# Will this change to a Trainium2 kernel pass its check?

The kernel runs 3 model parts in a row (gptneo, difft, gpt2xl) on the 8 cores of one Trainium2 chip. It is written with Tile and Bass and kept as a source tree under src/, which a build step joins into one file. The check builds it, runs it in the instruction-level simulator with the race detector on, and compares the outputs with a reference. The source before the change passes.

## The change

~~~diff
--- a/src/common/consts.py
+++ b/src/common/consts.py
@@ -12,7 +12,8 @@
     nc.gpsimd.affine_select(out=far[:], in_=far[:], pattern=[[1, 128]], compare_op=ALU.is_ge, fill=NEG, base=-1, channel_multiplier=-1)
     ones = pool.new("c.ones", [128, 128], F32)
     nc.vector.memset(ones[:], 1.0)
+    nc.vector.memset(pool.new("c.eps", [128, 1], F32)[:], ctx.eps)
     ones16 = pool.new("c.ones16", [128, 128], BF16)
     nc.vector.memset(ones16[:], 1.0)
-BUFFERS = {"c.ident": 256, "c.causal": 256, "c.far": 256, "c.ones": 512, "c.ones16": 256}
+BUFFERS = {"c.ident": 256, "c.causal": 256, "c.far": 256, "c.ones": 512, "c.eps": 4, "c.ones16": 256}
 
--- a/src/common/ctx.py
+++ b/src/common/ctx.py
@@ -7,7 +7,7 @@
     def __init__(self, tc, ins, outs):
         self.tc, self.nc, self.ins, self.outs = tc, tc.nc, ins, outs
         self.pid = tc.nc.partition_id()
-        self.turn = 0
+        self.turn, self.act_set, self.eps = 0, None, 1e-5
         self.ex = {}
     def open(self, stack, buffers, order, plans):
         tc, self.plans = self.tc, plans
--- a/src/common/norm.py
+++ b/src/common/norm.py
@@ -16,10 +16,8 @@
     full, rest = divmod(count, 128)
     k1 = full + bool(rest) if k1 is None else k1
     return [(128, slice(k0, min(k1, full)))] + ([(rest, slice(full, full + 1))] if rest and k1 > full else [])
-def rsqrt_of(ctx, sums, count, eps, n):
-    v = ctx.small.tile([128, n], F32, name="var", tag="var", bufs=2)
-    ctx.nc.vector.tensor_scalar(out=v[:], in0=sums, scalar1=1.0 / count, scalar2=eps, op0=ALU.mult, op1=ALU.add)
-    return rsqrt(ctx, v[:])
+def rsqrt_of(ctx, sums, count, eps):
+    return rsqrt(ctx, sums, eps, 1.0 / count)
 def mean_of(ctx, x16, count, n, plus=None):
     mean = ctx.small.tile([128, n], F32, name="mean", tag="mean", bufs=2)
     sums = column_sums(ctx, x16, count, n)
@@ -39,7 +37,7 @@
     for p, ks in parts(count):
         nc.scalar.activation(out=sq[0:p, ks, :], in_=c[0:p, ks, :], func=ACTF.Square)
     yield True
-    r = rsqrt_of(ctx, column_sums(ctx, sq, count, n), count, eps, n)
+    r = rsqrt_of(ctx, column_sums(ctx, sq, count, n), count, eps)
     scaled = ctx.sums.tile([128, k, n], F32, name="scaled", tag="scaled")
     for piece in range(out.pieces):
         k0, k1 = out.span(piece)
--- a/src/common/rsqrt.py
+++ b/src/common/rsqrt.py
@@ -1,17 +1,15 @@
-from concourse import mybir
-from src.common.types import ALU, F32
-MAGIC = 0x5F1FFFF9
-STEPS = ((0.703952253, 0.703952253 * 2.38924456), (0.5, 1.5))
-def rsqrt(ctx, v, name="rsqrt"):
-    nc, (p, n) = ctx.nc, v.shape
+from src.common.types import ACTF, F32
+LN_EXP = "natural_log_exp_and_others"
+def use_ln_exp(ctx):
+    if ctx.act_set != LN_EXP:
+        ctx.nc.scalar.preload_act_table_set(LN_EXP)
+        ctx.act_set = LN_EXP
+def rsqrt(ctx, v, eps, scale=1.0, name="rsqrt"):
+    p, n = v.shape
+    use_ln_exp(ctx)
     y = ctx.small.tile([128, n], F32, name=name, tag=name, bufs=2)[0:p, :]
-    t = ctx.small.tile([128, n], F32, name=name + "_t", tag=name + "_t", bufs=2)[0:p, :]
-    bits = t.bitcast(mybir.dt.int32)
-    nc.vector.tensor_scalar(out=bits, in0=v.bitcast(mybir.dt.int32), scalar1=1, scalar2=None, op0=ALU.logical_shift_right)
-    nc.vector.tensor_scalar(out=y.bitcast(mybir.dt.int32), in0=bits, scalar1=-1, scalar2=MAGIC, op0=ALU.mult, op1=ALU.add)
-    for slope, top in STEPS:
-        nc.vector.tensor_tensor(out=t, in0=y, in1=y, op=ALU.mult)
-        nc.vector.scalar_tensor_tensor(out=t, in0=t, scalar=-slope, in1=v, op0=ALU.mult, op1=ALU.mult)
-        nc.vector.scalar_tensor_tensor(out=y, in0=t, scalar=top, in1=y, op0=ALU.add, op1=ALU.mult)
+    ctx.nc.scalar.activation(out=y, in_=v, func=ACTF.Ln, bias=ctx.arena["c.eps"][0:p, :], scale=scale)
+    assert eps == ctx.eps
+    ctx.nc.scalar.activation(out=y, in_=y, func=ACTF.Exp, scale=-0.5)
     return y
 
--- a/src/common/softmax.py
+++ b/src/common/softmax.py
@@ -1,8 +1,10 @@
+from src.common.rsqrt import use_ln_exp
 from src.common.types import ACTF, ALU, AXIS, BF16
 def exp_rows(ctx, scores, name="exps", width=512):
     nc, (rows, n) = ctx.nc, scores.shape
     top, total = ctx.tiny("row_max"), ctx.tiny("row_sum")
     nc.vector.tensor_reduce(out=top[0:rows, :], in_=scores, axis=AXIS.X, op=ALU.max, negate=True)
+    use_ln_exp(ctx)
     e = ctx.work.tile([128, width], BF16, name=name, tag=name, bufs=4)
     nc.scalar.activation(out=e[0:rows, 0:n], in_=scores, func=ACTF.Exp, bias=top[0:rows, :], scale=1.0, accum_out=total[0:rows, :])
     inv = ctx.tiny("row_inv")
--- a/src/common/stream.py
+++ b/src/common/stream.py
@@ -6,15 +6,15 @@
         self.behind = None
     def gate(self, arrival):
         self.behind = arrival
-    def load(self, tile, pieces):
+    def load(self, tile, pieces, queues=None):
         tc, sem = self.ctx.tc, self.sems[self.next % RING]
         self.next += 1
         with tc.tile_critical(name=f"load_{self.next}", done={(sem, 16 * len(pieces)): [tile[:]]}):
             if self.behind:
                 self.ctx.nc.sync.wait_ge(*self.behind)
                 self.behind = None
-            for out, in_ in pieces:
-                self.ctx.nc.sync.dma_start(out=out, in_=in_).then_inc(sem, 16)
+            for n, (out, in_) in enumerate(pieces):
+                (queues[n % len(queues)] if queues else self.ctx.nc.sync).dma_start(out=out, in_=in_).then_inc(sem, 16)
 class Panels:
     def __init__(self, ctx, name, rows, cols, per, dtype, part=128):
         self.per, self.rows, self.part, self.cols = per, rows, part, cols
--- a/src/common/vectors.py
+++ b/src/common/vectors.py
@@ -5,7 +5,8 @@
         rows = sum(-(-v.shape[0] // 128) for _, v in vectors)
         assert rows <= 128
         stage = self.stage = ctx.arena.new(f"{name}.rows", [128, 128], BF16)
-        nc.gpsimd.memset(stage[:], 0.0)
+        if any(v.shape[0] % 128 for _, v in vectors):
+            nc.gpsimd.memset(stage[:], 0.0)
         row = 0
         for key, v in vectors:
             full, rest = divmod(v.shape[0], 128)
--- a/src/difft/attn.py
+++ b/src/difft/attn.py
@@ -31,7 +31,7 @@
             nc.tensor.matmul(m, lhsT=turned[u][:, j, :], rhs=v[:, j, :], start=j == 0, stop=j == keys - 1)
         sq, total = ctx.work.tile([128, VE], BF16, name="mix_sq", tag="mix_sq", bufs=1), ctx.tiny("mix_ss")
         nc.scalar.activation(out=sq[:], in_=m, func=ACTF.Square, accum_out=total[:])
-        r = rsqrt_of(ctx, total[:], VE, EPS, 1)
+        r = rsqrt_of(ctx, total[:], VE, EPS)
         nc.vector.tensor_scalar_mul(out=r, in0=r, scalar1=OUT_SCALE)
         mixed[u] = ctx.work.tile([128, 2, E], BF16, name="mixn", tag="mixn")
         nc.vector.scalar_tensor_tensor(out=mixed[u][:].rearrange("p h e -> p (h e)"), in0=m, scalar=r, in1=a["d.gh"][:], op0=ALU.mult, op1=ALU.mult)
--- a/src/difft/ffn.py
+++ b/src/difft/ffn.py
@@ -10,6 +10,7 @@
         f, is_up = m
         if not is_up:
             gates[f] = ctx.work.tile([128, 384], F32, name="silu", tag="silu")
+            ctx.act_set = None
             ctx.nc.scalar.activation(out=gates[f][:, 0:n], in_=bank, func=ACTF.Silu)
         else:
             ctx.nc.vector.tensor_tensor(out=hid[:, f, :], in0=bank, in1=gates[f][:, 0:n], op=ALU.mult)
--- a/src/difft/load.py
+++ b/src/difft/load.py
@@ -1,3 +1,4 @@
+from src.common.rsqrt import use_ln_exp
 from src.common.stream import Panels
 from src.common.types import ACTF, ALU, AXIS, BF16, F32
 from src.common.vectors import Columns
@@ -32,6 +33,7 @@
     pairs = lam[:].rearrange("p (m two) e -> p m two e", two=2)
     nc.vector.tensor_tensor(out=prod[:], in0=pairs[:, :, 0, :], in1=pairs[:, :, 1, :], op=ALU.mult)
     nc.vector.tensor_reduce(out=dots[:], in_=prod[:], axis=AXIS.X, op=ALU.add)
+    use_ln_exp(ctx)
     nc.scalar.activation(out=dots[:], in_=dots[:], func=ACTF.Exp)
     cut = arena.new("d.cut", [128, 1], F32)
     nc.vector.tensor_tensor(out=cut[:], in0=dots[:, 0:1], in1=dots[:, 1:2], op=ALU.subtract)
--- a/src/gpt2xl/config.py
+++ b/src/gpt2xl/config.py
@@ -14,8 +14,8 @@
     "x.cols": (91 * 4, "g.qa", "end"),
     "x.cols.rows": (256, "load", "g.qa"),
     "x.mask": (4, "load", "x.a"),
-    "x.raw": (RAW * STAGE * 512, "g.ob", "g.fa"),
-    "x.kT": (2 * B * PITCH * 2, "g.fa", "x.a"),
+    "x.raw": (RAW * STAGE * 512, "load", "g.ob"),
+    "x.kT": (2 * B * PITCH * 2, "g.qb", "x.a"),
     "x.v": (B * 256 * 2, "d.fa", "x.a"),
     "x.qz": (6 * ZPITCH * 2, "d.fa", "x.a"),
     "x.x3": (SLOTS * 2, "d.qb", "x.a"),
--- a/src/gpt2xl/ffn.py
+++ b/src/gpt2xl/ffn.py
@@ -9,6 +9,7 @@
     hid, w, outs = a.new("x.hid", [128, KF, B], BF16), ctx.xw["up"], blocks(HID)
     def done(f, bank):
         n = bank.shape[0]
+        ctx.act_set = None
         ctx.nc.scalar.activation(out=hid[0:n, f, :], in_=bank, func=ACTF.Gelu_apprx_tanh, bias=ctx.x("b_up", f)[0:n, :], scale=1.0)
     width = dict(outs)
     yield from weights_still(ctx, outs, range(KD), lambda k, f: w(k)[:, f * 128 : f * 128 + width[f]], sequences(ctx.ex["x.h1"]), B, done)
--- a/src/gpt2xl/load.py
+++ b/src/gpt2xl/load.py
@@ -47,7 +47,7 @@
                 _past(ctx, raw, "gpt2xl_k_past", b + RAW * STAGE)
             yield True
 def values(ctx):
-    ctx.nc.gpsimd.memset(ctx.arena.new("x.qz", [128, 2, 3, ZPITCH], BF16)[:], 0.0)
+    ctx.nc.vector.memset(ctx.arena.new("x.qz", [128, 2, 3, ZPITCH], BF16)[:], 0.0)
     ctx.xv = []
     for b in range(0, B, STAGE):
         ctx.xv.append(ctx.arena.piece("x.v", b * 512, [128, STAGE, 4, 64], BF16))
--- a/src/gpt2xl/oproj.py
+++ b/src/gpt2xl/oproj.py
@@ -7,7 +7,7 @@
     nc, count = ctx.nc, 0
     sums = ctx.ex[name]
     send = sums.parts[0]
-    nc.gpsimd.memset(send[:], 0.0)
+    nc.vector.memset(send[:], 0.0)
     for part in (range(0, 10), range(10, KD)):
         bank = ctx.mm()
         view = bank[:, 0 : len(part) * B].rearrange("p (d b) -> p d b", b=B)
--- a/src/gptneo/ffn.py
+++ b/src/gptneo/ffn.py
@@ -6,6 +6,7 @@
     n = tokens(c)
     hid = ctx.arena.new(f"g.hid.{c}", [128, KF, n], BF16)
     def done(f, bank):
+        ctx.act_set = None
         ctx.nc.scalar.activation(out=hid[:, f, :], in_=bank, func=ACTF.Gelu_apprx_tanh, bias=ctx.g("b_up", f), scale=1.0)
     yield from weights_still(ctx, [(f, 128) for f in range(KF)], range(KD), lambda k, f: ctx.gw["up"](k)[:, f * 128 : (f + 1) * 128], ctx.ex[f"g.h1.{c}"], n, done, lead=3, pieces=2)
 def down(ctx, c):
--- a/src/gptneo/load.py
+++ b/src/gptneo/load.py
@@ -7,7 +7,7 @@
 def rows(ctx):
     own = ctx.arena.new("g.own", [80, D], BF16)
     x = ctx.ins["gptneo_x"].rearrange("(g r i) d -> g r i d", g=5, r=8)
-    ctx.stream.load(own, [(own[g * 16 : g * 16 + 16, :], x[g, ctx.mine(1, 1), :, :].rearrange("r i d -> (r i) d")) for g in range(5)])
+    ctx.stream.load(own, [(own[g * 16 : g * 16 + 16, :], x[g, ctx.mine(1, 1), :, :].rearrange("r i d -> (r i) d")) for g in range(5)], (ctx.nc.sync, ctx.nc.scalar))
 def _panels(ctx, name, rows, cols, per, src):
     w = ctx.gw[name] = Panels(ctx, f"g.w{name}", rows, cols, per, BF16)
     w.load(ctx.stream, [(slice(0, cols), ctx.ins[src])])
@@ -16,8 +16,8 @@
     for n in ("k", "q", "v"):
         _panels(ctx, n, D, HEADS * E, 8, f"gptneo_w_{n}")
 def weights2(ctx):
-    ctx.stream.gate(ctx.ex["g.h0.b"].exchange.arrived[1])
     _panels(ctx, "o", HEADS * E, D, 2, "gptneo_w_o")
+def weights3(ctx):
     _panels(ctx, "up", D, HID, 4, "gptneo_w_up")
     _panels(ctx, "dn", HID, D, 2, "gptneo_w_down")
 def columns(ctx):
--- a/src/gptneo/qkv.py
+++ b/src/gptneo/qkv.py
@@ -8,12 +8,12 @@
 def layer_norm(ctx):
     nc, a = ctx.nc, ctx.arena
     x, xn = a["g.own"], a.new("g.xn", [80, D], BF16)
-    stats, mv, var = (t[0:80, :] for t in (ctx.tiny("bn", 24), ctx.tiny("mv", 2), ctx.tiny("ln_var")))
+    stats, mv = (t[0:80, :] for t in (ctx.tiny("bn", 24), ctx.tiny("mv", 2)))
     for j in range(4):
         nc.vector.bn_stats(out=stats[:, 6 * j : 6 * j + 6], in_=x[:, 512 * j : 512 * j + 512])
     nc.vector.bn_aggr(out=mv, in_=stats.rearrange("p (j s) -> p j s", j=4))
-    nc.vector.tensor_scalar_add(out=var, in0=mv[:, 1:2], scalar1=EPS)
-    nc.vector.tensor_scalar(out=xn[:], in0=x[:], scalar1=mv[:, 0:1], scalar2=rsqrt(ctx, var), op0=ALU.subtract, op1=ALU.mult)
+    nc.vector.tensor_scalar(out=xn[:], in0=x[:], scalar1=mv[:, 0:1], scalar2=rsqrt(ctx, mv[:, 1:2], EPS), op0=ALU.subtract, op1=ALU.mult)
+    ctx.g1.turn()
     banks = [turn(ctx, [xn[:, (k + j) * 128 : (k + j + 1) * 128] for j in range(8)], 80, 128) for k in range(0, KD, 8)]
     for c in CHUNKS:
         n, s0 = slots(c), CHUNKS[c][0] * OWN
--- a/src/schedule.py
+++ b/src/schedule.py
@@ -9,13 +9,14 @@
     g_load.rows(c)
     consts.make(c)
     g_load.columns(c)
+    g_qkv.layer_norm(c)
+    g_load.weights1(c)
     g_load.more_columns(c)
     d_load.small(c)
-    c.g1.turn()
-    g_qkv.layer_norm(c)
-    g_load.weights1(c)
     x_load.small(c)
+    c.stream.gate(c.ex["g.h0.b"].exchange.arrived[1])
     g_load.weights2(c)
+    x_load.first_keys(c)
 def prepare(c):
     c.g.turn()
     yield True
@@ -27,19 +28,19 @@
 def g_qa(c):
     weave(g_qkv.qkv(c, "a"), (prepare(c), 4, 1))
 def g_qb(c):
-    weave(g_qkv.qkv(c, "b"), (chain(g_attn.attention(c, "a"), g_oproj.project(c, "a")), 1, 1))
+    weave(g_qkv.qkv(c, "b"), (chain(g_attn.attention(c, "a"), g_oproj.project(c, "a")), 1, 0.8), (x_load.keys(c), 2, 1.3))
+    g_load.weights3(c)
 def g_ob(c):
-    x_load.first_keys(c)
-    weave(g_attn.attention(c, "b"), (g_oproj.middle(c, "a"), 3, 1.5))
+    weave(g_attn.attention(c, "b"), (g_oproj.middle(c, "a"), 1, 1.5))
     run(g_oproj.project(c, "b"))
 def g_fa(c):
-    weave(chain(g_ffn.up(c, "a"), g_ffn.down(c, "a")), (x_load.keys(c), 1, 2.4), (g_oproj.middle(c, "b"), 7, 2.5), (g_finish.sums(c, "a"), 25, 4))
+    weave(chain(g_ffn.up(c, "a"), g_ffn.down(c, "a")), (g_oproj.middle(c, "b"), 7, 2.5), (g_finish.sums(c, "a"), 25, 4))
 def g_ub(c):
     d_load.weights1(c)
     weave(g_ffn.up(c, "b"), (g_finish.finish(c, "a"), 5, 1), (d_qkv.qkv(c, "a"), 11, 1.5))
 def g_db(c):
     d_load.weights2(c)
-    weave(g_ffn.down(c, "b"), (chain(d_attn.attention(c, "a"), d_oproj.project(c, "a")), 1, 1.2), (g_finish.sums(c, "b"), 9, 4), (d_oproj.middle(c, "a"), 15, 1))
+    weave(g_ffn.down(c, "b"), (chain(d_attn.attention(c, "a"), d_oproj.project(c, "a")), 1, 1.2), (d_oproj.middle(c, "a"), 14, 1), (g_finish.sums(c, "b"), 9, 4))
 def d_fa(c):
     x_load.values(c)
     weave(chain(d_ffn.up(c, "a"), d_ffn.down(c, "a")), (g_finish.finish(c, "b"), 1, 3))
~~~

## Review

The diff makes the memset of the staging tile in src/common/vectors.py conditional on a vector length that is not a multiple of 128. This read of the whole file is to show which rows of that tile are loaded, which are later read, and what transposes them.

~~~text
$ cat -n src/common/vectors.py | sed -n '1,45p'
1	from src.common.types import BF16, F32
2	class Columns:
3	    def __init__(self, ctx, name, vectors, queue):
4	        nc, self.at, self.ctx, self.name = ctx.nc, {}, ctx, name
5	        rows = sum(-(-v.shape[0] // 128) for _, v in vectors)
6	        assert rows <= 128
7	        stage = self.stage = ctx.arena.new(f"{name}.rows", [128, 128], BF16)
8	        nc.gpsimd.memset(stage[:], 0.0)
9	        row = 0
10	        for key, v in vectors:
11	            full, rest = divmod(v.shape[0], 128)
12	            if full:
13	                queue.dma_start(out=stage[row : row + full, :], in_=v[0 : full * 128].rearrange("(r c) -> r c", c=128))
14	            if rest:
15	                queue.dma_start(out=stage[row + full : row + full + 1, 0:rest], in_=v[full * 128 : full * 128 + rest].rearrange("(r c) -> r c", r=1))
16	            self.at[key] = (row, full + bool(rest))
17	            row += full + bool(rest)
18	        self.rows = rows
19	    def turn(self):
20	        ctx, rows = self.ctx, self.rows
21	        bank = ctx.tp()
22	        ctx.nc.tensor.transpose(bank[:, 0:rows], self.stage[0:rows, :], ctx.arena["c.ident"][0:rows, 0:rows])
23	        self.tile = ctx.arena.new(self.name, [128, rows], F32)
24	        ctx.nc.vector.tensor_copy(out=self.tile[:], in_=bank[:, 0:rows])
25	    def __call__(self, key, k=None):
26	        row, n = self.at[key]
27	        return self.tile[:, row : row + n] if k is None else self.tile[:, row + k : row + k + 1]
~~~

In src/common/vectors.py the transpose at line 22 reads rows 0 to rows of the stage, and lines 12-15 load each of those rows, in full where the length divides by 128. The diff also moves ctx.g1.turn() into layer_norm in src/gptneo/qkv.py; which tiles and banks stand around that call, and in which order?

~~~text
$ cat -n src/gptneo/qkv.py | sed -n '1,60p'
1	from src.common.evac import evac
2	from src.common.matmul import weights_still
3	from src.common.norm import spread
4	from src.common.rsqrt import rsqrt
5	from src.common.transpose import turn
6	from src.common.types import ALU, BF16, F32
7	from src.gptneo.config import CHUNKS, D, E, EPS, HEADS, KD, OWN, SCALE, T, slots, tokens
8	def layer_norm(ctx):
9	    nc, a = ctx.nc, ctx.arena
10	    x, xn = a["g.own"], a.new("g.xn", [80, D], BF16)
11	    stats, mv, var = (t[0:80, :] for t in (ctx.tiny("bn", 24), ctx.tiny("mv", 2), ctx.tiny("ln_var")))
12	    for j in range(4):
13	        nc.vector.bn_stats(out=stats[:, 6 * j : 6 * j + 6], in_=x[:, 512 * j : 512 * j + 512])
14	    nc.vector.bn_aggr(out=mv, in_=stats.rearrange("p (j s) -> p j s", j=4))
15	    nc.vector.tensor_scalar_add(out=var, in0=mv[:, 1:2], scalar1=EPS)
16	    nc.vector.tensor_scalar(out=xn[:], in0=x[:], scalar1=mv[:, 0:1], scalar2=rsqrt(ctx, var), op0=ALU.subtract, op1=ALU.mult)
17	    banks = [turn(ctx, [xn[:, (k + j) * 128 : (k + j + 1) * 128] for j in range(8)], 80, 128) for k in range(0, KD, 8)]
18	    for c in CHUNKS:
19	        n, s0 = slots(c), CHUNKS[c][0] * OWN
20	        for piece, bank in enumerate(banks):
21	            k, part = 8 * piece, ctx.sums.tile([128, 8, n], F32, name="ln_part", tag="centred")
22	            nc.vector.tensor_tensor(out=part[:], in0=bank[:, :, s0 : s0 + n], in1=spread(ctx.g1("g_a")[:, k : k + 8], n), op=ALU.mult)
23	            nc.vector.tensor_tensor(out=ctx.ex[f"g.h0.{c}"].own(piece)[:], in0=part[:], in1=spread(ctx.g1("b_a")[:, k : k + 8], n), op=ALU.add)
24	            ctx.ex[f"g.h0.{c}"].send(piece)
25	def qkv(ctx, c):
26	    a, n, g = ctx.arena, tokens(c), len(CHUNKS[c])
27	    t0 = CHUNKS[c][0] * 128
28	    if c == "a":
29	        a.new("g.kT", [128, HEADS, T], BF16)
30	        a.new("g.v", [128, 5, HEADS * E], BF16)
31	    qT = a.new(f"g.qT.{c}", [128, HEADS, n], BF16)
32	    def done(m, bank):
33	        what, h = m
34	        view = bank.rearrange("p (r g i) -> p r g i", r=8, g=g)
35	        if what == "v":
36	            vT = ctx.work.tile([128, n], BF16, name="vT", tag="vT")
37	            out = vT[:]
38	        else:
39	            out = a["g.kT"][:, h, t0 : t0 + n] if what == "k" else qT[:, h, :]
40	        evac(ctx, out.rearrange("p (g r i) -> p r g i", r=8, g=g), view, scale=SCALE if what == "q" else None)
41	        if what == "v":
42	            rows = turn(ctx, [vT[:, j * 128 : (j + 1) * 128] for j in range(g)], 128, 128)
43	            evac(ctx, a["g.v"][:, CHUNKS[c][0] : CHUNKS[c][0] + g, h * E : (h + 1) * E], rows)
44	    outs = [((what, h), 128) for what, h in (("k", 0), ("q", 0), ("k", 1), ("q", 1), ("v", 0), ("v", 1))]
45	    yield from weights_still(ctx, outs, range(KD), lambda k, m: ctx.gw[m[0]](k)[:, m[1] * E : (m[1] + 1) * E], ctx.ex[f"g.h0.{c}"], n, done, lead=2, pieces=2)
~~~

In src/gptneo/qkv.py line 17 keeps a list of transposed banks, and ctx.g1.turn() would now stand between lines 16 and 17, so its bank from ctx.tp() (src/common/vectors.py line 21) is taken just ahead of them. Which pools and buffer counts does src/common/ctx.py, also touched by the diff, set up for tp and the arena?

~~~text
$ cat -n src/common/ctx.py | sed -n '1,75p'
1	import concourse.bass as bass
2	from src.common.arena import Arena
3	from src.common.exchange import Mesh
4	from src.common.stream import Stream
5	from src.common.types import BF16, F32
6	class Ctx:
7	    def __init__(self, tc, ins, outs):
8	        self.tc, self.nc, self.ins, self.outs = tc, tc.nc, ins, outs
9	        self.pid = tc.nc.partition_id()
10	        self.turn = 0
11	        self.ex = {}
12	    def open(self, stack, buffers, order, plans):
13	        tc, self.plans = self.tc, plans
14	        self.small = stack.enter_context(tc.sbuf_pool(name="small", bufs=4))
15	        self.work = stack.enter_context(tc.sbuf_pool(name="work", bufs=2))
16	        self.sums = stack.enter_context(tc.sbuf_pool(name="sums", bufs=1))
17	        self.arena = Arena(stack.enter_context(tc.sbuf_pool(name="arena", bufs=1)), buffers, order)
18	        self.stream, self.mesh = Stream(self), Mesh(self)
19	        self.psum = {
20	            "mm": stack.enter_context(tc.psum_pool(name="ps_mm", bufs=3)),
21	            "tp": stack.enter_context(tc.psum_pool(name="ps_tp", bufs=2)),
22	            "at": stack.enter_context(tc.psum_pool(name="ps_at", bufs=2)),
23	            "st": stack.enter_context(tc.psum_pool(name="ps_st", bufs=1)),
24	        }
25	    def mm(self, kind="mm"):
26	        return self.psum[kind].tile([128, 512], F32, name=f"bank_{kind}", tag=kind)
27	    def tp(self):
28	        return self.psum["tp"].tile([128, 1024], BF16, name="bank_tp", tag="tp")
29	    def tiny(self, name, cols=1):
30	        return self.small.tile([128, cols], F32, name=name, tag=name)
31	    def mine(self, step, count):
32	        return bass.ds(self.pid * step, count)
~~~

In src/common/ctx.py line 21 gives tp two buffers and line 17 hands BUFFERS and an order to the Arena. The diff moves x.raw to load through g.ob and x.kT to g.qb onwards. How does src/common/arena.py, imported at line 2, place those tiles?

~~~text
$ cat -n src/common/arena.py | sed -n '1,80p'
1	import random
2	from src.common.types import size_of
3	LINE = 64
4	def _place(names, spans):
5	    placed, offsets = [], {}
6	    for name in names:
7	        size, lo, hi = spans[name]
8	        spot = 0
9	        for start, end in sorted((o, o + n) for o, n, a, b in placed if a <= hi and lo <= b):
10	            if spot + size <= start:
11	                break
12	            spot = max(spot, end)
13	        placed.append((spot, size, lo, hi))
14	        offsets[name] = spot
15	    return offsets, max(o + n for o, n, _, _ in placed)
16	def pack(buffers, order, tries=60):
17	    at, spans = {s: n for n, s in enumerate(order)}, {}
18	    for name, (size, first, last) in buffers.items():
19	        spans[name] = (-(-size // LINE) * LINE, at[first], at[last])
20	        assert at[first] <= at[last], name
21	    need = max(sum(n for n, lo, hi in spans.values() if lo <= s <= hi) for s in range(len(order)))
22	    draw, names = random.Random(1), sorted(spans, key=lambda b: (-spans[b][0], b))
23	    best = _place(names, spans)
24	    for _ in range(tries):
25	        if best[1] > need:
26	            noise = {b: spans[b][0] * (spans[b][2] - spans[b][1] + 1) ** draw.uniform(0, 1) * draw.uniform(0.5, 1.5) for b in names}
27	            best = min(best, _place(sorted(names, key=lambda b: -noise[b]), spans), key=lambda r: r[1])
28	    return best
29	class Arena:
30	    def __init__(self, pool, buffers, order):
31	        self.pool, self.buffers, self.tiles = pool, buffers, {}
32	        self.offsets, self.used = pack(buffers, order)
33	    def new(self, name, shape, dtype):
34	        free = size_of(dtype)
35	        for n in shape[1:]:
36	            free *= n
37	        assert free <= self.buffers[name][0], (name, free, self.buffers[name])
38	        assert name not in self.tiles, name
39	        self.tiles[name] = self.pool.tile(list(shape), dtype, name=name.replace(".", "_"), offset=self.offsets[name])
40	        return self.tiles[name]
41	    def piece(self, name, at, shape, dtype):
42	        free = size_of(dtype)
43	        for n in shape[1:]:
44	            free *= n
45	        assert at + free <= self.buffers[name][0], (name, at, free)
46	        key = f"{name}.{at}"
47	        self.tiles[key] = self.pool.tile(list(shape), dtype, name=key.replace(".", "_"), offset=self.offsets[name] + at)
48	        return self.tiles[key]
49	    def __getitem__(self, name):
50	        return self.tiles[name]
~~~

The diff moves the gate call from weights2 to start in src/schedule.py and adds queues to Stream.load. This read of src/common/stream.py is to show how many semaphores the ring has and where a gate stands on the queue.

~~~text
$ cat -n src/common/stream.py | sed -n '1,45p'
1	from src.common.types import size_of
2	RING = 16
3	class Stream:
4	    def __init__(self, ctx):
5	        self.ctx, self.sems, self.next = ctx, [ctx.tc.alloc_semaphore(f"stream_{i}") for i in range(RING)], 0
6	        self.behind = None
7	    def gate(self, arrival):
8	        self.behind = arrival
9	    def load(self, tile, pieces):
10	        tc, sem = self.ctx.tc, self.sems[self.next % RING]
11	        self.next += 1
12	        with tc.tile_critical(name=f"load_{self.next}", done={(sem, 16 * len(pieces)): [tile[:]]}):
13	            if self.behind:
14	                self.ctx.nc.sync.wait_ge(*self.behind)
15	                self.behind = None
16	            for out, in_ in pieces:
17	                self.ctx.nc.sync.dma_start(out=out, in_=in_).then_inc(sem, 16)
18	class Panels:
19	    def __init__(self, ctx, name, rows, cols, per, dtype, part=128):
20	        self.per, self.rows, self.part, self.cols = per, rows, part, cols
21	        blocks = -(-rows // part)
22	        at, self.tiles = 0, []
23	        for first in range(0, blocks, per):
24	            n = min(per, blocks - first)
25	            self.tiles.append(ctx.arena.piece(name, at, [part, n, cols], dtype))
26	            at += n * cols * size_of(dtype)
27	    def __call__(self, k):
28	        return self.tiles[k // self.per][0 : min(self.part, self.rows - k * self.part), k % self.per, :]
29	    def load(self, stream, sources):
30	        p = self.part
31	        for t, tile in enumerate(self.tiles):
32	            r0, pieces = t * self.per * p, []
33	            full = min(self.per, (self.rows - r0) // p)
34	            rest = min(self.rows, r0 + self.per * p) - r0 - full * p
35	            for cols, src in sources:
36	                if full:
37	                    pieces.append((tile[:, 0:full, cols], src[r0 : r0 + full * p, :].rearrange("(k p) e -> p k e", p=p)))
38	                if rest:
39	                    pieces.append((tile[0:rest, full, cols], src[r0 + full * p : r0 + full * p + rest, :]))
40	            stream.load(tile, pieces)
~~~

In src/common/arena.py lines 18-27 and 39 place each buffer by phase span, and src/common/stream.py line 14 waits for a gate on the sync queue ahead of one load only, with a ring of 16 semaphores. In src/schedule.py, which phases call first_keys, keys, the weight loads and the turns that use those spans?

~~~text
$ cat -n src/schedule.py | sed -n '1,80p'
1	from src.common import consts, output
2	from src.common.order import chain, part, run, weave
3	from src.common.output import Output, token_tiles
4	from src.common.shared import open_exchange
5	from src.difft import attn as d_attn, config as d_config, ffn as d_ffn, finish as d_finish, load as d_load, oproj as d_oproj, qkv as d_qkv
6	from src.gpt2xl import attn as x_attn, config as x_config, ffn as x_ffn, load as x_load, oproj as x_oproj, qkv as x_qkv
7	from src.gptneo import attn as g_attn, config as g_config, ffn as g_ffn, finish as g_finish, load as g_load, oproj as g_oproj, qkv as g_qkv
8	def start(c):
9	    g_load.rows(c)
10	    consts.make(c)
11	    g_load.columns(c)
12	    g_load.more_columns(c)
13	    d_load.small(c)
14	    c.g1.turn()
15	    g_qkv.layer_norm(c)
16	    g_load.weights1(c)
17	    x_load.small(c)
18	    g_load.weights2(c)
19	def prepare(c):
20	    c.g.turn()
21	    yield True
22	    yield from g_load.residual(c)
23	    yield True
24	    d_load.work(c)
25	    yield True
26	    c.x.turn()
27	def g_qa(c):
28	    weave(g_qkv.qkv(c, "a"), (prepare(c), 4, 1))
29	def g_qb(c):
30	    weave(g_qkv.qkv(c, "b"), (chain(g_attn.attention(c, "a"), g_oproj.project(c, "a")), 1, 1))
31	def g_ob(c):
32	    x_load.first_keys(c)
33	    weave(g_attn.attention(c, "b"), (g_oproj.middle(c, "a"), 3, 1.5))
34	    run(g_oproj.project(c, "b"))
35	def g_fa(c):
36	    weave(chain(g_ffn.up(c, "a"), g_ffn.down(c, "a")), (x_load.keys(c), 1, 2.4), (g_oproj.middle(c, "b"), 7, 2.5), (g_finish.sums(c, "a"), 25, 4))
37	def g_ub(c):
38	    d_load.weights1(c)
39	    weave(g_ffn.up(c, "b"), (g_finish.finish(c, "a"), 5, 1), (d_qkv.qkv(c, "a"), 11, 1.5))
40	def g_db(c):
41	    d_load.weights2(c)
42	    weave(g_ffn.down(c, "b"), (chain(d_attn.attention(c, "a"), d_oproj.project(c, "a")), 1, 1.2), (g_finish.sums(c, "b"), 9, 4), (d_oproj.middle(c, "a"), 15, 1))
43	def d_fa(c):
44	    x_load.values(c)
45	    weave(chain(d_ffn.up(c, "a"), d_ffn.down(c, "a")), (g_finish.finish(c, "b"), 1, 3))
46	def d_qb(c):
47	    x_load.weights1(c)
48	    weave(d_qkv.qkv(c, "b"), (chain(d_finish.finish(c, "a"), x_qkv.first_norm(c)), 5, 1.5))
49	def d_ab(c):
50	    weave(d_attn.attention(c, "b"), (x_qkv.qkv(c), 1, 0.6))
51	    run(d_oproj.project(c, "b"))
52	def x_a(c):
53	    weave(chain(x_attn.attention(c), x_oproj.project(c)), (d_oproj.middle(c, "b"), 4, 3))
54	def d_ub(c):
55	    c.stream.gate(c.ex["d.h1.b"].exchange.arrived[1])
56	    x_load.weights2(c)
57	    x_load.weights3(c)
58	    c.out = [Output(c, 0, f"g.nat.{k}", g_config.slots(k), g_config.D) for k in "ab"] + [Output(c, 1, "d.nat.a", d_config.slots("a"), d_config.D)]
59	    turns = [o.turn(c.arena[y], o.width) for o, y in zip(c.out, ("g.y.a", "g.y.b", "d.y.a"))]
60	    weave(d_ffn.up(c, "b"), (x_oproj.middle(c), 3, 2), (chain(*turns), 2, 0.7))
61	    c.out_sent = output.send(c, "first", c.out)
62	def d_db(c):
63	    run(d_ffn.down(c, "b"))
64	    tiles = [token_tiles(c, 0, g_config.CHUNKS[k], g_config.OWN) for k in "ab"] + [token_tiles(c, 1, d_config.CHUNKS["a"], d_config.OWN)]
65	    output.store(c, "first", c.out, c.out_sent, tiles)
66	def x_f(c):
67	    weave(chain(x_ffn.up(c), x_ffn.down(c)), (d_finish.finish(c, "b"), 8, 4))
68	def end(c):
69	    y1, y2 = Output(c, 1, "d.nat.b", d_config.slots("b"), d_config.D), Output(c, 2, "x.rows", x_config.OWN, x_config.D)
70	    run(y1.turn(c.arena["d.y.b"], y1.width))
71	    sent = output.send(c, "second", [y1])
72	    run(x_ffn.finish(c))
73	    run(y2.turn(c.arena["x.y"], y2.width))
74	    last = output.send(c, "third", [y2])
75	    output.store(c, "second", [y1], sent, [token_tiles(c, 1, d_config.CHUNKS["b"], d_config.OWN)])
76	    rows = c.outs[2].rearrange("(r j) d -> r j d", j=x_config.OWN)
77	    output.store(c, "third", [y2], last, [[(slice(0, x_config.OWN), x_config.OWNERS, rows)]])
78	PHASES = [
79	    ("load", ("g.h0.a", "g.h0.b"), lambda c: start(c)),
80	    ("g.qa", (), lambda c: g_qa(c)),
~~~

The same spans decide the keys and first_keys of src/gpt2xl/load.py, which the diff moves in src/schedule.py into g_qb and load. Which raw tiles do first_keys, keys and _past load and rewrite, and which banks or attributes do they use?

~~~text
$ cat -n src/gpt2xl/load.py | sed -n '1,62p'
1	import numpy as np
2	from src.common.evac import evac
3	from src.common.stream import Panels
4	from src.common.transpose import turn
5	from src.common.types import BF16, F32
6	from src.common.vectors import Columns
7	from src.gpt2xl.config import B, D, HID, PAST, PITCH, QKV, RAW, STAGE, ZPITCH
8	def weights1(ctx):
9	    ins, w = ctx.ins, {}
10	    ctx.xw = w
11	    w["qkv"] = Panels(ctx, "x.wqkv", D, 3 * QKV, 7, BF16)
12	    w["qkv"].load(ctx.stream, [(slice(j * QKV, (j + 1) * QKV), ins[f"gpt2xl_w_{n}"][:, ctx.mine(192, QKV)]) for j, n in enumerate(("q", "k", "v"))])
13	    w["o"] = Panels(ctx, "x.wo", QKV, D, 2, BF16)
14	    w["o"].load(ctx.stream, [(slice(0, D), ins["gpt2xl_w_o"][ctx.mine(192, QKV), :])])
15	def weights2(ctx):
16	    w = ctx.xw
17	    w["up"] = Panels(ctx, "x.wup", D, HID, 7, BF16)
18	    w["up"].load(ctx.stream, [(slice(0, HID), ctx.ins["gpt2xl_w_up"])])
19	def weights3(ctx):
20	    w = ctx.xw
21	    w["dn"] = Panels(ctx, "x.wdn", HID, D, 4, BF16)
22	    w["dn"].load(ctx.stream, [(slice(0, D), ctx.ins["gpt2xl_w_down"])])
23	def small(ctx):
24	    ins = ctx.ins
25	    own = [(n, ins[f"gpt2xl_{n}"][ctx.mine(192, QKV)]) for n in ("b_q", "b_k", "b_v")]
26	    ctx.x = Columns(ctx, "x.cols", own + [(n, ins[f"gpt2xl_{n}"]) for n in ("g_a", "b_a", "b_o", "g_m", "b_m", "b_down", "b_up")], ctx.nc.sync)
27	    counts = np.ones((8, 128, 1), np.float32)
28	    counts[0:7, 64:128] = 0.0
29	    table = ctx.nc.inline_tensor(counts, name="head_counts")
30	    mask = ctx.arena.new("x.mask", [128, 1], F32)
31	    ctx.nc.sync.dma_start(out=mask[:], in_=table[ctx.mine(1, 1), :, :].rearrange("r p o -> p (r o)"))
32	def _past(ctx, tile, name, b):
33	    src = ctx.ins[name][b : b + STAGE, ctx.mine(3, 4), :, :]
34	    ctx.stream.load(tile, [(tile[:, :, h, :], src[:, h, :, :].rearrange("b s e -> s b e")) for h in range(4)])
35	def first_keys(ctx):
36	    ctx.x_raw = [ctx.arena.piece("x.raw", n * STAGE * 512, [128, STAGE, 4, 64], BF16) for n in range(RAW)]
37	    for n, raw in enumerate(ctx.x_raw):
38	        _past(ctx, raw, "gpt2xl_k_past", n * STAGE)
39	def keys(ctx):
40	    kT = ctx.arena.new("x.kT", [128, 2, B, PITCH], BF16)
41	    for n, b in enumerate(range(0, B, STAGE)):
42	        raw = ctx.x_raw[n % RAW]
43	        for pair in range(2):
44	            bank = turn(ctx, [raw[:, j, 2 * pair : 2 * pair + 2, :].rearrange("p h e -> p (h e)") for j in range(STAGE)], 128, 128)
45	            evac(ctx, kT[:, pair, b : b + STAGE, 0:PAST], bank, on="act")
46	            if pair and b + RAW * STAGE < B:
47	                _past(ctx, raw, "gpt2xl_k_past", b + RAW * STAGE)
48	            yield True
49	def values(ctx):
50	    ctx.nc.gpsimd.memset(ctx.arena.new("x.qz", [128, 2, 3, ZPITCH], BF16)[:], 0.0)
51	    ctx.xv = []
52	    for b in range(0, B, STAGE):
53	        ctx.xv.append(ctx.arena.piece("x.v", b * 512, [128, STAGE, 4, 64], BF16))
54	        _past(ctx, ctx.xv[-1], "gpt2xl_v_past", b)
~~~

src/schedule.py lines 30-42 show the phases: the new order moves keys to g_qb and weights3 behind it, and src/gpt2xl/load.py lines 35-48 reload raw after both pairs are turned. Still open are RAW, STAGE and B, the phase spans of the gptneo panels, the EPS values against 1e-5, callers of rsqrt, and takers of tp. Which values and lines hold them?

~~~text
$ grep -rnE 'ctx\.tp\(\)|^(RAW|STAGE|B|PITCH|B, |D, |HID|KD|EPS)\b.*=|EPS = |EPS, .* = |RAW, |rsqrt(_of)?\(|"g\.(wup|wdn|wo|wk|own|xn)|f"g\.w|"x\.(raw|kT)"|c\.eps|1e-5' src
src/gptneo/config.py:2:KD, KF = D // 128, HID // 128
src/gptneo/config.py:3:EPS, SCALE = 1e-5, 0.0884
src/gptneo/config.py:16:    "g.wk": (KD * HEADS * E * 2, "load", "g.qb"),
src/gptneo/config.py:18:    "g.wo": (HEADS * D * 2, "load", "g.ob"),
src/gptneo/config.py:19:    "g.wup": (KD * HID * 2, "load", "g.ub"),
src/gptneo/config.py:20:    "g.wdn": (KF * D * 2, "load", "g.db"),
src/gptneo/config.py:29:    "g.own": (D * 2, "load", "g.qa"),
src/gptneo/config.py:30:    "g.xn": (D * 2, "load", "g.qa"),
src/gptneo/load.py:8:    own = ctx.arena.new("g.own", [80, D], BF16)
src/gptneo/load.py:12:    w = ctx.gw[name] = Panels(ctx, f"g.w{name}", rows, cols, per, BF16)
src/gptneo/load.py:28:    nc, own = ctx.nc, ctx.arena["g.own"]
src/gptneo/qkv.py:10:    x, xn = a["g.own"], a.new("g.xn", [80, D], BF16)
src/gptneo/qkv.py:16:    nc.vector.tensor_scalar(out=xn[:], in0=x[:], scalar1=mv[:, 0:1], scalar2=rsqrt(ctx, var), op0=ALU.subtract, op1=ALU.mult)
src/common/transpose.py:3:    view = ctx.tp()[0:cols, 0 : len(blocks) * rows].rearrange("p (b r) -> p b r", r=rows)
src/common/norm.py:19:def rsqrt_of(ctx, sums, count, eps, n):
src/common/norm.py:22:    return rsqrt(ctx, v[:])
src/common/norm.py:42:    r = rsqrt_of(ctx, column_sums(ctx, sq, count, n), count, eps, n)
src/common/vectors.py:21:        bank = ctx.tp()
src/common/rsqrt.py:4:STEPS = ((0.703952253, 0.703952253 * 2.38924456), (0.5, 1.5))
src/common/rsqrt.py:5:def rsqrt(ctx, v, name="rsqrt"):
src/difft/config.py:2:KD, KF = D // 128, HID // 128
src/difft/config.py:3:EPS, SCALE, OUT_SCALE, LAM0 = 1e-5, 0.102062073, 0.4, 0.6
src/difft/attn.py:34:        r = rsqrt_of(ctx, total[:], VE, EPS, 1)
src/gpt2xl/config.py:1:B, D, E, PAST, HID, QKV = 48, 1600, 64, 128, 800, 256
src/gpt2xl/config.py:2:KD, KF = -(-D // 128), -(-HID // 128)
src/gpt2xl/config.py:3:EPS, SCALE = 1e-5, 0.125
src/gpt2xl/config.py:6:STAGE, RAW = 8, 2
src/gpt2xl/config.py:17:    "x.raw": (RAW * STAGE * 512, "g.ob", "g.fa"),
src/gpt2xl/config.py:18:    "x.kT": (2 * B * PITCH * 2, "g.fa", "x.a"),
src/gpt2xl/attn.py:8:    kT, qz, vT = a["x.kT"], a["x.qz"], a["x.vT"]
src/gpt2xl/load.py:7:from src.gpt2xl.config import B, D, HID, PAST, PITCH, QKV, RAW, STAGE, ZPITCH
src/gpt2xl/load.py:36:    ctx.x_raw = [ctx.arena.piece("x.raw", n * STAGE * 512, [128, STAGE, 4, 64], BF16) for n in range(RAW)]
src/gpt2xl/load.py:40:    kT = ctx.arena.new("x.kT", [128, 2, B, PITCH], BF16)
src/gpt2xl/qkv.py:24:    kT, qz = a["x.kT"], a["x.qz"]
~~~

All three configs set EPS to 1e-5, the gptneo panels up and dn span load to g.ub and g.db, RAW is 2, STAGE 8 and B 48. The tp users are src/common/transpose.py:3 and src/common/vectors.py:21. The diff alters weave numbers for middle, so what do the two numbers mean in src/common/order.py, imported by src/schedule.py line 2?

~~~text
$ cat -n src/common/order.py | sed -n '1,50p'
1	def run(*stages):
2	    for stage in stages:
3	        for _ in stage:
4	            pass
5	def weave(main, *sides):
6	    due = [float(start) for _, start, _ in sides]
7	    open_ = [True] * len(sides)
8	    for unit, _ in enumerate(main, 1):
9	        for n, (stage, _, every) in enumerate(sides):
10	            while open_[n] and unit >= due[n]:
11	                open_[n] = next(stage, None) is not None
12	                due[n] += every
13	    for n, (stage, _, _) in enumerate(sides):
14	        if open_[n]:
15	            run(stage)
16	def chain(*stages):
17	    for stage in stages:
18	        yield from stage
19	def part(stage, units):
20	    for _ in range(units):
21	        if next(stage, None) is None:
22	            return
23	        yield True
~~~

In src/common/order.py lines 6-12, the first number is the unit of the first step and the second the distance. In g_db, the chain starts at unit 1 with a distance of 1.2, and middle now starts at 14 instead of 15. What steps do attention and project in src/difft take, and what does middle read first?

~~~text
$ grep -rnE 'yield|for .* in .*:$|def (attention|project|middle|_)|ctx\.ex\[|CHUNKS =|HEADS.* =|^D, |layer_norm|norm\(' src/difft
src/difft/config.py:4:CHUNKS = {"a": (0,), "b": (1, 2, 3)}
src/difft/config.py:14:def _per_chunk(name, size, first, last):
src/difft/config.py:47:for _c in CHUNKS:
src/difft/attn.py:7:def attention(ctx, c):
src/difft/attn.py:15:        for m in range(2):
src/difft/attn.py:30:        for j in range(keys):
src/difft/attn.py:40:    yield from pipeline(list(enumerate(CHUNKS[c])), (scores, 0), (turn_probs, 2), (mix, 3), (turn_mix, 5))
src/difft/finish.py:6:    yield from ctx.ex[f"d.d.{c}"].sums(y)
src/difft/ffn.py:17:    yield from weights_still(ctx, order, range(KD), lambda k, m: ctx.dw["gu"](k)[:, m[1] * HID + m[0] * 128 : m[1] * HID + (m[0] + 1) * 128], ctx.ex[f"d.h1.{c}"], n, done, lead=3, pieces=2)
src/difft/ffn.py:20:    sums = ctx.ex[f"d.d.{c}"]
src/difft/ffn.py:24:    yield from weights_still(ctx, [(d, 128) for d in range(KD)], range(KF), lambda k, d: ctx.dw["dn"](k)[:, d * 128 : (d + 1) * 128], lambda k: hid[:, k, :], n, done)
src/difft/load.py:22:    for j, n in enumerate(("cos", "sin")):
src/difft/qkv.py:27:    h0 = ctx.ex[f"d.h0.{c}"]
src/difft/qkv.py:28:    for p in range(h0.pieces):
src/difft/qkv.py:30:        for j in range(len(CHUNKS[c])):
src/difft/qkv.py:33:    for j, g in enumerate(CHUNKS[c]):
src/difft/qkv.py:42:        yield from tokens_still(ctx, lambda k: rows[:, k, j * 128 : (j + 1) * 128], 128, range(KD), [(0, 2 * VE, "mm"), (2 * VE, VE, "at")],
src/difft/oproj.py:6:def project(ctx, c):
src/difft/oproj.py:8:    sums, mixT = ctx.ex[f"d.o.{c}"], a[f"d.mixT.{c}"]
src/difft/oproj.py:12:    yield from weights_still(ctx, [(d, 128) for d in range(KD)], range(2), lambda h, d: ctx.dw["o"](h)[:, d * 128 : (d + 1) * 128], lambda h: mixT[:, h, :], n, done)
src/difft/oproj.py:13:def middle(ctx, c):
src/difft/oproj.py:16:    yield from ctx.ex[f"d.o.{c}"].sums(y)
src/difft/oproj.py:18:    yield from norm(ctx, ctx.ex[f"d.h1.{c}"], x1, D, n, EPS, ctx.d("g_m"))
~~~

In src/difft/oproj.py line 16, middle starts with ctx.ex d.o.a sums, and line 12 makes project a weights_still over KD outputs; src/difft/attn.py line 40 runs a pipeline with delays to 5 for one item in chunk a. The step counts are not shown. How does sums yield in src/common?

~~~text
$ grep -rnE 'yield|def (weights_still|pipeline|sums|send|own|_\w+|collect|norm)\b|wait_ge|arrived|send\(|for .* in (range|enumerate|outs|groups|work).*:$' src/common
src/common/transpose.py:4:    for b, block in enumerate(blocks):
src/common/norm.py:31:def norm(ctx, out, x, count, n, eps, gain, bias=None, mean=None):
src/common/norm.py:41:    yield True
src/common/norm.py:44:    for piece in range(out.pieces):
src/common/norm.py:53:        out.send(piece)
src/common/rank0.py:12:def send(mesh, name, blocks):
src/common/rank0.py:14:    arrived = mesh.ctx.tc.alloc_semaphore(f"rank0_{name}", fresh=True)
src/common/rank0.py:21:                nc.gpsimd.remote_dma(recv[rank, :, :], rows, arrived, local, pid=target.pnc, routing_id=target.rid, dma_engine_mask=engines)
src/common/rank0.py:23:    return arrived, CORES * ENGINES * len(blocks)
src/common/ctx.py:7:    def __init__(self, tc, ins, outs):
src/common/output.py:6:    def __init__(self, ctx, which, name, n, width):
src/common/output.py:11:        for d in range(0, count // 128, 4):
src/common/output.py:15:            yield True
src/common/output.py:19:            yield True
src/common/output.py:23:def send(ctx, name, outputs):
src/common/output.py:24:    return rank0.send(ctx.mesh, name, [(o.recv, o.rows[:]) for o in outputs])
src/common/arena.py:4:def _place(names, spans):
src/common/arena.py:24:    for _ in range(tries):
src/common/arena.py:30:    def __init__(self, pool, buffers, order):
src/common/arena.py:49:    def __getitem__(self, name):
src/common/stream.py:4:    def __init__(self, ctx):
src/common/stream.py:14:                self.ctx.nc.sync.wait_ge(*self.behind)
src/common/stream.py:19:    def __init__(self, ctx, name, rows, cols, per, dtype, part=128):
src/common/stream.py:23:        for first in range(0, blocks, per):
src/common/stream.py:27:    def __call__(self, k):
src/common/stream.py:31:        for t, tile in enumerate(self.tiles):
src/common/shared.py:2:def _tiles(ctx, name, shape, pieces):
src/common/shared.py:8:    def __init__(self, ctx, send, recv, k, n, pieces):
src/common/shared.py:13:    def own(self, p):
src/common/shared.py:17:    def send(self, p):
src/common/shared.py:22:    def __call__(self, k):
src/common/shared.py:26:    def __init__(self, ctx, send, recv, k, n, pieces):
src/common/shared.py:37:    def sums(self, y):
src/common/shared.py:38:        for p in range(self.pieces):
src/common/shared.py:46:                yield True
src/common/order.py:8:    for unit, _ in enumerate(main, 1):
src/common/order.py:9:        for n, (stage, _, every) in enumerate(sides):
src/common/order.py:13:    for n, (stage, _, _) in enumerate(sides):
src/common/order.py:18:        yield from stage
src/common/order.py:20:    for _ in range(units):
(70 lines in all)
~~~

The src/common lines show sums yielding inside a piece loop at src/common/shared.py 37-46; the output stopped at 40 of 70 lines, so the loops of pipeline and weights_still were not shown. Where do the loop heads, each bare yield and the send calls stand, and what is the width of difft?

~~~text
$ grep -rnE 'yield True|yield$|def (weights_still|pipeline|sums)|\bD, .* = |^[A-Z, ]*\bD\b.* = [0-9(]|\.send\(|"d\.o\.|f"d\.o|for .* in .*(outs|stages|steps|items|lead|chunk).*:$|for p in range|done=\{' src
src/gptneo/config.py:1:T, D, HEADS, E, HID = 640, 2048, 2, 128, 1024
src/gptneo/finish.py:5:def sums(ctx, c):
src/gptneo/load.py:34:        yield True
src/gptneo/qkv.py:24:            ctx.ex[f"g.h0.{c}"].send(piece)
src/schedule.py:21:    yield True
src/schedule.py:23:    yield True
src/schedule.py:25:    yield True
src/schedule.py:61:    c.out_sent = output.send(c, "first", c.out)
src/schedule.py:71:    sent = output.send(c, "second", [y1])
src/schedule.py:74:    last = output.send(c, "third", [y2])
src/schedule.py:85:    ("g.db", ("g.d.b", "d.o.a", "d.h1.a"), lambda c: g_db(c)),
src/schedule.py:88:    ("d.ab", ("d.o.b",), lambda c: d_ab(c)),
src/common/norm.py:41:    yield True
src/common/norm.py:53:        out.send(piece)
src/common/output.py:15:            yield True
src/common/output.py:19:            yield True
src/common/output.py:24:    return rank0.send(ctx.mesh, name, [(o.recv, o.rows[:]) for o in outputs])
src/common/arena.py:18:    for name, (size, first, last) in buffers.items():
src/common/stream.py:12:        with tc.tile_critical(name=f"load_{self.next}", done={(sem, 16 * len(pieces)): [tile[:]]}):
src/common/shared.py:6:    return [ctx.arena.piece(name, p * size, [128, *shape], BF16) for p in range(pieces)]
src/common/shared.py:37:    def sums(self, y):
src/common/shared.py:38:        for p in range(self.pieces):
src/common/shared.py:46:                yield True
src/common/order.py:2:    for stage in stages:
src/common/order.py:17:    for stage in stages:
src/common/order.py:23:        yield True
src/common/matmul.py:2:def weights_still(ctx, outs, ks, weight, moving, n, done, kind="mm", lead=0, pieces=1):
src/common/matmul.py:15:                        yield True
src/common/matmul.py:19:                        yield True
src/common/matmul.py:26:            yield True
src/common/matmul.py:29:    yield True
src/common/exchange.py:53:        with self.ctx.tc.tile_critical(name=name, done={(step, 1): tensors}):
src/common/exchange.py:54:            yield
src/common/exchange.py:58:        with self.ctx.tc.tile_critical(name=f"wait_{name}", done={(step, 1): [tensor]}):
src/common/softmax.py:13:def pipeline(units, *phases):
src/common/softmax.py:19:        yield True
src/difft/config.py:1:T, D, HID, E, VE = 512, 1536, 512, 96, 192
src/difft/config.py:49:    EXCHANGES[f"d.o.{_c}"] = ("sums", f"d.so.{_c}", f"d.ro.{_c}", KD, slots(_c), 2)
src/difft/qkv.py:28:    for p in range(h0.pieces):
src/difft/oproj.py:8:    sums, mixT = ctx.ex[f"d.o.{c}"], a[f"d.mixT.{c}"]
(47 lines in all)
~~~

Whether the chain steps due by unit 14 complete project is unsettled: src/difft/config.py line 49 gives d.o exchanges 2 pieces and KD 12, but the bodies of src/common/matmul.py, src/common/shared.py and pipeline were not read. The earlier start of middle stays open, as do the activation table preload and total memory. Does the changed kernel pass the check?

## Verdict

1. The change moves ctx.g1.turn() into layer_norm, shifts keys and raw loads earlier, moves rsqrt to Ln and Exp, and retunes weaves.
2. The tp pool has two buffers (src/common/ctx.py:21). layer_norm holds two banks (D 2048 / 128 / 8, src/gptneo/qkv.py:17) until lines 18-24 read them with g1. The new turn stands before both; its copy (src/common/vectors.py:24) can free its bank without them. No cycle arises. Placed after them, it would wait for a bank whose readers need its tile. This risk weighs most and closes.
3. The skipped memset leaves no unwritten row: src/common/vectors.py:12-15 fills the rows that line 22 reads.
4. x.raw is created in load and last turned in g_qb, inside load to g.ob; x.kT starts at g.qb. The up and dn panels already span from load. src/common/arena.py:9 separates overlapping spans. Total size was not computed and stays open.
5. The gate still precedes the o panel, and layer_norm still issues its sends before it. The two queues of the rows load share one count of 16 times five pieces; reuse of that semaphore was not read in the library.
6. EPS is 1e-5 in all three configs, so the assertion holds. Preload order was not read.
7. In g_db, middle starts at unit 14 instead of 15. Whether piece 0 is sent by then stays open; it is weighed as likely harmless.

Forecast: passes.

## The check

~~~text
tile_stack_gptneo_difft_gpt2xl.py: 39 modules, 1386 lines
Relative error of output 0 in the simulator: 4.757e-03
Relative error of output 1 in the simulator: 6.747e-03
Relative error of output 2 in the simulator: 8.115e-03
1 passed
~~~

## What the pass rests on

The check passed, with errors of 4.757e-03, 6.747e-03 and 8.115e-03, though that output alone does not say why. The place of ctx.g1.turn() ahead of the two kept banks was judged the weightiest point. Does the kernel still build when that one call moves behind the banks line, with nothing else altered?

The tp pool has two buffers (src/common/ctx.py line 21), and layer_norm keeps both in banks until the loop over CHUNKS reads them. That loop also reads the g1 columns. With ctx.g1.turn() first, its bank is copied out and freed before the second kept bank needs the slot. Moved behind the banks line, it asks for a third bank while both are held, and the reads that would release them stand later and need the tile that this turn fills, so Tile's scheduler should find a slot that is never released.

~~~diff
--- a/src/gptneo/qkv.py
+++ b/src/gptneo/qkv.py
@@ -13,8 +13,8 @@
         nc.vector.bn_stats(out=stats[:, 6 * j : 6 * j + 6], in_=x[:, 512 * j : 512 * j + 512])
     nc.vector.bn_aggr(out=mv, in_=stats.rearrange("p (j s) -> p j s", j=4))
     nc.vector.tensor_scalar(out=xn[:], in0=x[:], scalar1=mv[:, 0:1], scalar2=rsqrt(ctx, mv[:, 1:2], EPS), op0=ALU.subtract, op1=ALU.mult)
+    banks = [turn(ctx, [xn[:, (k + j) * 128 : (k + j + 1) * 128] for j in range(8)], 80, 128) for k in range(0, KD, 8)]
     ctx.g1.turn()
-    banks = [turn(ctx, [xn[:, (k + j) * 128 : (k + j + 1) * 128] for j in range(8)], 80, 128) for k in range(0, KD, 8)]
     for c in CHUNKS:
         n, s0 = slots(c), CHUNKS[c][0] * OWN
         for piece, bank in enumerate(banks):
~~~

The build should be refused as a deadlock by Tile's scheduler, with a text about waiting for a tile slot, likely naming bank_tp at src/common/vectors.py line 21; the simulator should not run.

~~~text
tile_stack_gptneo_difft_gpt2xl.py: 39 modules, 1386 lines
E   concourse.bass_interp.DeadlockException: Deadlock detected!
E   Tile bank_tp_207 (needed by I-208, InstMatmult from src/common/vectors.py:23) is waiting for a slot of tag 'tp' of pool 'ps_tp' (bufs=2); all of that tag's slots are held by bank_tp_189, bank_tp_198.
E   If the tiles on a line above must be live at the same time, raise bufs= for their tag or give some of them another tag.
Core 0 deadlocked waiting for tile slot bank_tp_207 (space=PSUM, bytes=262144, tag=Some("tp_ps_tp_117")) in I-208
(cores stuck: [0]; every core's waits and its program are in check.log)
1 failed
~~~

## Why

In src/gptneo/qkv.py, layer_norm keeps two bank_tp tiles in banks until its loop reads them, and the tp pool has two buffers (src/common/ctx.py line 21). The loop also reads the g1 tile, which ctx.g1.turn() fills through one more bank_tp. The source before the change and the changed kernel call that turn ahead of the two banks, and both passed. With only that call moved behind the banks line, Tile's scheduler reported a deadlock at the build: bank_tp_207 waited for a tp slot while bank_tp_189 and bank_tp_198 held both. The runs do not isolate the earlier raw loads, the Ln and Exp path, the two queues or the new weave numbers. In these versions, turning g1 before the two kept banks held, and turning it after them, with two tp buffers, failed.

Read before the verdict: src/common/vectors.py:1-45, src/gptneo/qkv.py:1-60, src/common/ctx.py:1-75, src/common/arena.py:1-80, src/common/stream.py:1-45, src/schedule.py:1-80, src/gpt2xl/load.py:1-62, src/common/order.py:1-50.
